# Will this change to a Trainium2 kernel pass its check?

The kernel runs 3 model parts in a row (nomic, lumina, bloom560) on the 8 cores of one Trainium2 chip. It is written with Tile and Bass and kept as a source tree under src/, which a build step joins into one file. The check builds it, runs it in the instruction-level simulator with the race detector on, and compares the outputs with a reference. The source before the change passes.

## The change

~~~diff
--- a/src/common/rope.py
+++ b/src/common/rope.py
@@ -3,27 +3,28 @@
     out = []
     for key, src in (("cos", cos), ("sin", sin)):
         nat = arena.tile(f"{tag}_{key}_nat", [P, tokens // P, 32], BF)
-        out.append(stream.load(nat, [(nat[:], src.rearrange("(t p) e -> p t e", p=P))], queue))
+        out.append(stream.load(nat, [(nat[:], src.rearrange("(p r) e -> p r e", p=P))], queue))
     return out
 def turn_tables(nc, arena, consts, tag, tables, pairs=False):
     out = []
     for key, nat in zip(("cos", "sin"), tables):
-        tiles = nat.shape[1]
-        wide = arena.tile(f"{tag}_{key}_wide", [P, tiles, P], BF)
+        near = nat.shape[1]
+        wide = arena.tile(f"{tag}_{key}_wide", [P, near, P], BF)
         if not pairs:
             dst = wide[:].rearrange("p t (r e) -> p t r e", e=32)
-            nc.scalar.copy(dst, nat[:].unsqueeze(2).to_broadcast([P, tiles, 4, 32]))
+            nc.scalar.copy(dst, nat[:].unsqueeze(2).to_broadcast([P, near, 4, 32]))
         else:
             for h in range(2):
                 dst = wide[:, :, h * 64 : h * 64 + 64].rearrange("p t (e r) -> p t e r", r=2)
-                nc.scalar.copy(dst, nat[:].unsqueeze(3).to_broadcast([P, tiles, 32, 2]))
-        table = arena.tile(f"{tag}_{key}", [P, tiles * P], BF)
-        for t0 in range(0, tiles, 8):
-            n = min(8, tiles - t0)
+                nc.scalar.copy(dst, nat[:].unsqueeze(3).to_broadcast([P, near, 32, 2]))
+        table = arena.tile(f"{tag}_{key}", [P, near * P], BF)
+        home = table[:].rearrange("q (p r) -> q r p", r=near)
+        for r0 in range(0, near, 8):
+            n = min(8, near - r0)
             ps = arena.bank("vec", [P, n, P], BF)
-            for t in range(n):
-                nc.tensor.transpose(ps[:, t, :], wide[:, t0 + t, :], consts.ident)
-            nc.vector.tensor_copy(table[:, t0 * P : (t0 + n) * P], ps[:].rearrange("p t n -> p (t n)"))
+            for r in range(n):
+                nc.tensor.transpose(ps[:, r, :], wide[:, r0 + r, :], consts.ident)
+            nc.vector.tensor_copy(home[:, r0 : r0 + n, :], ps[:])
         out.append(table)
     return out
 def turn(nc, arena, consts_turn, tag, raw, cos, sin, n):
--- a/src/lumina/plan.py
+++ b/src/lumina/plan.py
@@ -3,13 +3,13 @@
 from src.common.norm import row_bufs
 from src.lumina.config import BLOCK, CHUNKS, COLS, DIM, HALF_CHUNKS, HEADS, LAG, MOD_COLS, TILES, TOKENS
 BUFS = [
-    Buf("l_vec_rows", 256, "n.in", "n.in"),
-    Buf("l_vec", 24 * 4, "n.in", "l.qkv"),
+    Buf("l_vec_rows", 256, "n.att", "n.att"),
+    Buf("l_vec", 24 * 4, "n.att", "l.qkv"),
     *[Buf(f"l_{k}_nat", TILES * 32 * 2, "n.mix", "n.mix") for k in ("cos", "sin")],
     *[Buf(f"l_{k}_wide", TILES * 256, "n.mix", "n.mix") for k in ("cos", "sin")],
     *[Buf(f"l_{k}", TOKENS * 2, "n.mix", "n.mix") for k in ("cos", "sin")],
-    Buf("l_cond", CHUNKS * 2, "n.in", "n.att"),
-    Buf("l_wmod", 2 * 3 * MOD_COLS * 256, "n.in", "n.qkv"),
+    Buf("l_cond", CHUNKS * 2, "n.mix", "n.mix"),
+    Buf("l_wmod", 2 * 3 * MOD_COLS * 256, "n.in", "n.mix"),
     Buf("l_mymod", MOD_COLS * 4, "n.in", "n.mix"),
     Buf("l_modrow", 512, "n.in", "n.mix"),
     Buf("l_modrows", 512, "n.in", "n.ffn"),
--- a/src/nomic/inputs.py
+++ b/src/nomic/inputs.py
@@ -12,12 +12,12 @@
     return tiles
 def load_heads(arena, stream, ins):
     raw = arena.tile("n_wqkv", [P, 3, CHUNKS, 192], BF)
-    parts = [(raw[:, i], ins[f"nomic_w_{k}"].rearrange("(c p) n -> p c n", p=P)) for i, k in enumerate("qkv")]
+    parts = [(raw[:, i], ins[f"nomic_w_{k}"].rearrange("(p c) n -> p c n", p=P)) for i, k in enumerate("qkv")]
     return stream.load(raw, parts, "scalar")
 def turn_x(nc, arena, consts, tiles, xt, t):
     ps = arena.bank("xt", [P, CHUNKS, P], BF)
     for c in range(CHUNKS):
-        nc.tensor.transpose(ps[:, c, :], tiles[t][:, c * P : (c + 1) * P], consts.ident)
+        nc.tensor.transpose(ps[:, c, :], tiles[t][:, c::CHUNKS], consts.ident)
     project.evacuate(nc, t, xt[:, :, t * P : (t + 1) * P], ps[:])
 def select_heads(nc, consts, raw, sel, i):
     own = sel[:, i, :, 0:64]
--- a/src/nomic/mix.py
+++ b/src/nomic/mix.py
@@ -4,7 +4,8 @@
 def project_mix(nc, ps, mix, wo):
     for n0, n in ((0, 512), (512, 256)):
         for r in range(8):
-            nc.tensor.matmul(ps[:, n0 : n0 + n], mix[:, r, :], wo[:, r, n0 : n0 + n], start=r == 0, stop=r == 7)
+            last = nc.tensor.matmul(ps[:, n0 : n0 + n], mix[:, r, :], wo[:, r, n0 : n0 + n], start=r == 0, stop=r == 7)
+    return last
 def first_norm(nc, arena, consts, tag, ps, x, cols, rows):
     n = x.shape[0]
     z = arena.tile(tag + "_z", [n, DIM], F32)
--- a/src/nomic/plan.py
+++ b/src/nomic/plan.py
@@ -7,8 +7,8 @@
     Buf("n_xt", CHUNKS * TOKENS * 2, "n.in", "n.att"),
     Buf("n_own", DIM * 2, "n.att", "n.mix"),
     Buf("n_own_r", DIM * 2, "n.att", "n.rest"),
-    Buf("n_vec_rows", 256, "n.in", "n.in"),
-    Buf("n_vec", 12 * 4, "n.in", "n.rest"),
+    Buf("n_vec_rows", 256, "n.att", "n.att"),
+    Buf("n_vec", 12 * 4, "n.att", "n.rest"),
     *[Buf(f"n_row_{k}", DIM * 2, "n.att", "n.rest") for k in ("g_a", "b_a", "g_m", "b_m")],
     *[Buf(f"n_{k}_nat", TILES * 32 * 2, "n.in", "n.qkv") for k in ("cos", "sin")],
     *[Buf(f"n_{k}_wide", TILES * 256, "n.in", "n.qkv") for k in ("cos", "sin")],
--- a/src/nomic/qkv.py
+++ b/src/nomic/qkv.py
@@ -37,7 +37,7 @@
             out = self.q[1][0:64, at : at + n]
             self.nc.vector.tensor_scalar(out, self.both[64:128, lo : lo + n], mask[64:128, 0:1], None, ALU.mult)
             self.nc.vector.scalar_tensor_tensor(out, self.both[64:128, hi : hi + n], mask[64:128, 1:2], out, ALU.mult, ALU.add)
-    def run(self, tiles, raw, tables, between):
+    def run(self, tiles, raw, tables):
         turn = lambda span: [inputs.turn_x(self.nc, self.arena, self.consts, tiles, self.xt, t) for t in span]
         select = lambda i: inputs.select_heads(self.nc, self.consts, raw, self.sel, i)
         turn(range(4))
@@ -53,7 +53,6 @@
         self.project(1, 2)
         self.rotate(1, 1)
         self.project(0, 0)
-        between()
         self.rotate(1, 2)
         self.project(0, 1)
         self.rotate(0, 0)
--- a/src/schedule.py
+++ b/src/schedule.py
@@ -49,33 +49,34 @@
             tiles = n_inputs.load_x(nc, arena, stream, ins)
             raw = n_inputs.load_heads(arena, stream, ins)
             tables = n_inputs.load_tables(arena, stream, ins)
-            n_cols = n_inputs.load_columns(nc, arena, consts, ins)
-            l_vecs = l_mod.load_vectors(nc, arena, consts, ins)
             own_mod = l_mod.OwnPart(nc, arena, stream, ins)
             own_mod.load()
             wo = n_weights.out_page(stream, ins)
             pages = stream_mod.Pages(n_weights.mlp_pages(stream, ins))
             pages.load(8)
-            own_mod.load()
         with scope("n_qkv"), tc.manual_schedule(engines={ENG.PE, ENG.Activation, ENG.DVE}):
             heads = n_qkv.Heads(nc, arena, consts)
-            heads.run(tiles, raw, tables, lambda: own_mod.multiply(l_vecs, (0, 1)))
+            heads.run(tiles, raw, tables)
         with scope("n_in"):
             own, own_rest = n_inputs.load_own(nc, arena, consts, ins)
             n_rows = n_inputs.load_rows(nc, arena, ins)
+            n_cols = n_inputs.load_columns(nc, arena, consts, ins)
+            l_vecs = l_mod.load_vectors(nc, arena, consts, ins)
         with scope("n_att"):
             recv = n_attend.attend(nc, tc, arena, pipe, consts, heads.q, heads.k, heads.xt, heads.sel)
-        with scope("l_mod"):
-            own_mod.multiply(l_vecs, (2, 3))
-            every = own_mod.share(tc, consts, l_vecs)
         with scope("n_mix"):
             main, rest = recv[:, :, 0 : n_config.MAIN], recv[:, :, n_config.MAIN :]
             ps, ps_rest = arena.bank("acc6", [128, 1024]), arena.bank("r_acc", [n_config.REST, 1024])
             n_mix.project_mix(nc, ps, main, wo)
-            n_mix.project_mix(nc, ps_rest, rest, wo)
+            last = n_mix.project_mix(nc, ps_rest, rest, wo)
             blocks = pages.load()
             x1t, x1 = n_mix.first_norm(nc, arena, consts, "n", ps[:, : n_config.DIM], own[:], n_cols, n_rows)
             xr1t, xr1 = n_mix.first_norm(nc, arena, consts, "nr", ps_rest[:, : n_config.DIM], own_rest[:], n_cols, n_rows)
+        with scope("l_mod"), tc.issue_after(last.ins):
+            own_mod.multiply(l_vecs, (0, 1))
+            own_mod.load()
+            own_mod.multiply(l_vecs, (2, 3))
+            every = own_mod.share(tc, consts, l_vecs)
         with scope("n_ffn"):
             acc = arena.bank("acc6", [128, 1024])
             glu.run(nc, arena, "n", "n_glu", x1t, blocks, len(blocks), [(acc, slice(0, n_config.MAIN), 1)], n_config.DIM)
~~~

## Review

The diff moves the second own_mod.load and both own_mod.multiply calls to a place after n_mix, and it changes the live spans of l_cond, l_wmod and l_vec. Which Buf entries and phase names does src/lumina/plan.py hold around that hunk, and which tiles end in the phases where the moved calls now stand?

~~~text
$ cat -n src/lumina/plan.py | sed -n '1,60p'
1	from src.common import attention, glu
2	from src.common.arena import Buf
3	from src.common.norm import row_bufs
4	from src.lumina.config import BLOCK, CHUNKS, COLS, DIM, HALF_CHUNKS, HEADS, LAG, MOD_COLS, TILES, TOKENS
5	BUFS = [
6	    Buf("l_vec_rows", 256, "n.in", "n.in"),
7	    Buf("l_vec", 24 * 4, "n.in", "l.qkv"),
8	    *[Buf(f"l_{k}_nat", TILES * 32 * 2, "n.mix", "n.mix") for k in ("cos", "sin")],
9	    *[Buf(f"l_{k}_wide", TILES * 256, "n.mix", "n.mix") for k in ("cos", "sin")],
10	    *[Buf(f"l_{k}", TOKENS * 2, "n.mix", "n.mix") for k in ("cos", "sin")],
11	    Buf("l_cond", CHUNKS * 2, "n.in", "n.att"),
12	    Buf("l_wmod", 2 * 3 * MOD_COLS * 256, "n.in", "n.qkv"),
13	    Buf("l_mymod", MOD_COLS * 4, "n.in", "n.mix"),
14	    Buf("l_modrow", 512, "n.in", "n.mix"),
15	    Buf("l_modrows", 512, "n.in", "n.ffn"),
16	    Buf("l_mod", 72 * 4, "n.in", "l.ffn"),
17	    *[Buf(f"l_gate_{k}", DIM * 2, "n.ffn", "l.out") for k in "am"],
18	    Buf("l_scale1", 2 * CHUNKS * 4, "n.in", "l.ffn"),
19	    Buf("l_mod0b", CHUNKS * 2, "n.mix", "n.ln2"),
20	    Buf("l_mod0w", CHUNKS * 256, "n.mix", "n.ln2"),
21	    *[Buf(f"l_w{h}", HALF_CHUNKS * 3 * COLS * 2, "n.mix", "n.ln2") for h in range(2)],
22	    Buf("l_wf", HALF_CHUNKS * 3 * COLS * 2, "n.ffn", "l.att"),
23	    Buf("l_fold", 2 * 3 * COLS * 4, "n.mix", "n.ln2"),
24	    Buf("l_bqk", 3 * 4, "n.ffn", "l.qkv"),
25	    Buf("l_bv", COLS * 2, "n.ffn", "l.att"),
26	    Buf("l_hat", HALF_CHUNKS * BLOCK * 2, "l.in", "l.in"),
27	    Buf("l_xn", HALF_CHUNKS * BLOCK * 2, "l.in", "l.qkv"),
28	    Buf("l_xall", 8 * HALF_CHUNKS * BLOCK * 2, "l.in", "l.att"),
29	    *[Buf(f"l_{k}{i}", 512 * 2, "l.qkv", "l.qkv") for k in ("raw", "sq", "ta", "tb", "nrm") for i in range(2)],
30	    *[Buf(f"l_rms{i}", 512 * 4, "l.qkv", "l.qkv") for i in range(2)],
31	    *[Buf(f"l_{k}_{g}", TOKENS * 2, "n.mix", "l.qkv") for k in ("cos", "sin") for g in ("q", "k", "qk")],
32	    Buf("l_gains", 4 * 2, "n.mix", "n.mix"),
33	    Buf("l_swapped", 4 * 4, "n.mix", "n.mix"),
34	    Buf("l_eps", 4, "n.in", "l.qkv"),
35	    *[Buf(f"l_{k}{h}", TOKENS * 2, "l.qkv", "l.att") for k in "qk" for h in range(HEADS)],
36	    Buf("l_v", TILES * HEADS * 256, "l.att", "l.att"),
37	    *attention.bufs(Buf, "l", TOKENS, TOKENS, "l.att", "l.att"),
38	    *[Buf(f"l_send{i}", 8 * BLOCK * 2, "l.att", "l.mix") for i in range(3)],
39	    *[Buf(f"l_recv{i}", 8 * BLOCK * 2, "l.att", "l.mix") for i in range(2)],
40	    Buf("l_pair", 4 * BLOCK * 2, "l.mix", "l.mix"),
41	    Buf("l_x2", DIM * 4, "l.mix", "l.out"),
42	    Buf("l_hat2", DIM * 2, "l.mix", "l.mix"),
43	    Buf("l_h2", CHUNKS * BLOCK * 2, "l.mix", "l.ffn"),
44	    Buf("l_h2both", 2 * CHUNKS * BLOCK * 2, "l.mix", "l.ffn"),
45	    Buf("l_part", DIM * 2, "l.ffn", "l.out"),
46	    Buf("l_parts", DIM * 2, "l.ffn", "l.out"),
47	    Buf("l_y", DIM * 2, "l.ffn", "b.in"),
48	    Buf("l_first", 8 * 16 * 2, "l.out", "b.in"),
49	    *glu.bufs(Buf, "l", 2 * BLOCK, LAG, "l.ffn", "l.ffn"),
50	    *row_bufs(Buf, "l_ln", "l.in", "l.mix"),
51	]
~~~

Lines 11, 12 and 15 of src/lumina/plan.py show the spans before the change: l_cond from n.in to n.att, l_wmod from n.in to n.qkv, l_modrows from n.in to n.ffn. The diff puts l_cond in n.mix alone and ends l_wmod in n.mix. Following OwnPart from the diff: where are l_cond, l_wmod, own_mod, issue_after, load_vectors and the Arena class named in src?

~~~text
$ grep -rnE 'l_cond|l_wmod|OwnPart|own_mod|issue_after|def load_vectors|def load_columns|load_tables|turn_tables|class Arena|\.phase\(|STEPS|PHASES|class Stream|class Pages|l_vecs|load_columns' src
src/schedule.py:51:            tables = n_inputs.load_tables(arena, stream, ins)
src/schedule.py:52:            n_cols = n_inputs.load_columns(nc, arena, consts, ins)
src/schedule.py:53:            l_vecs = l_mod.load_vectors(nc, arena, consts, ins)
src/schedule.py:54:            own_mod = l_mod.OwnPart(nc, arena, stream, ins)
src/schedule.py:55:            own_mod.load()
src/schedule.py:59:            own_mod.load()
src/schedule.py:62:            heads.run(tiles, raw, tables, lambda: own_mod.multiply(l_vecs, (0, 1)))
src/schedule.py:69:            own_mod.multiply(l_vecs, (2, 3))
src/schedule.py:70:            every = own_mod.share(tc, consts, l_vecs)
src/schedule.py:83:            turns = l_tables.make(nc, arena, stream, consts, ins, l_vecs)
src/schedule.py:94:        with scope("n_rest"), tc.issue_after(last.ins):
src/common/arena.py:37:class Arena:
src/common/stream.py:5:class Stream:
src/common/stream.py:32:class Pages:
src/common/rope.py:2:def load_tables(arena, stream, tag, cos, sin, tokens, queue="sync"):
src/common/rope.py:8:def turn_tables(nc, arena, consts, tag, tables, pairs=False):
src/common/gather.py:13:        with self.tc.issue_after(pool.keepalive_nop([pool.lower_ap(behind)]).ins):
src/nomic/inputs.py:33:def load_tables(arena, stream, ins):
src/nomic/inputs.py:34:    return rope.load_tables(arena, stream, "n", ins["nomic_cos"], ins["nomic_sin"], TOKENS, "scalar")
src/nomic/inputs.py:35:def load_columns(nc, arena, consts, ins):
src/nomic/qkv.py:44:        self.cos, self.sin = rope.turn_tables(self.nc, self.arena, self.consts, "n", tables)
src/lumina/tables.py:6:    nat = rope.load_tables(arena, stream, "l", ins["lumina_cos"], ins["lumina_sin"], TOKENS)
src/lumina/tables.py:7:    cos, sin = rope.turn_tables(nc, arena, consts, "l", nat, pairs=True)
src/lumina/plan.py:11:    Buf("l_cond", CHUNKS * 2, "n.in", "n.att"),
src/lumina/plan.py:12:    Buf("l_wmod", 2 * 3 * MOD_COLS * 256, "n.in", "n.qkv"),
src/lumina/modulation.py:4:def load_vectors(nc, arena, consts, ins):
src/lumina/modulation.py:10:class OwnPart:
src/lumina/modulation.py:18:            w = self.arena.tile("l_wmod", [P, 3, MOD_COLS * P], BF, bufs=2)
src/lumina/modulation.py:23:            self.cond = self.arena.tile("l_cond", [P, CHUNKS], BF)
~~~

The grep answered: OwnPart is at src/lumina/modulation.py:10, l_wmod at line 18 with two slots, l_cond at line 23, and load_vectors at line 4. Following those lines: what do load, multiply and share do with the two slots, banks and the l_vecs operand?

~~~text
$ cat -n src/lumina/modulation.py | sed -n '1,70p'
1	from src.common import exchange, vectors
2	from src.common.kinds import ACT, ALU, BF, F32, P
3	from src.lumina.config import CHUNKS, DIM, GATE_A, GATE_M, MOD_COLS, SCALE_A, SCALE_M, SHIFT_A
4	def load_vectors(nc, arena, consts, ins):
5	    gq, gk = ins["lumina_g_qn"], ins["lumina_g_kn"]
6	    return vectors.columns(nc, arena, consts, "l_vec", [
7	        ("cond", ins["lumina_cond"].rearrange("a d -> (a d)")), ("b_mod", ins["lumina_b_mod"]),
8	        ("q", (gq, gq)), ("k", (gk, gk)), ("qk", (gq, gk)),
9	    ])
10	class OwnPart:
11	    def __init__(self, nc, arena, stream, ins):
12	        self.nc, self.arena, self.stream = nc, arena, stream
13	        self.src = ins["lumina_w_mod"].rearrange("(c p) n -> p c n", p=P)
14	        self.parts = []
15	    def load(self):
16	        for _ in range(2):
17	            c0 = 3 * len(self.parts)
18	            w = self.arena.tile("l_wmod", [P, 3, MOD_COLS * P], BF, bufs=2)
19	            self.parts.append(self.stream.load(w, [(w[:], self.src[:, c0 : c0 + 3, :])]))
20	    def multiply(self, vecs, parts):
21	        nc = self.nc
22	        if parts[0] == 0:
23	            self.cond = self.arena.tile("l_cond", [P, CHUNKS], BF)
24	            nc.scalar.activation(self.cond[:], vecs["cond"], ACT.Silu)
25	            self.ps = self.arena.bank("mod", [P, MOD_COLS])
26	        for i in parts:
27	            for m in range(MOD_COLS):
28	                for c in range(3):
29	                    k = 3 * i + c
30	                    nc.tensor.matmul(self.ps[:, m : m + 1], self.parts[i][:, c, m * P : (m + 1) * P], self.cond[:, k : k + 1],
31	                                     start=k == m == 0, stop=k == CHUNKS - 1 and m == MOD_COLS - 1)
32	    def share(self, tc, consts, vecs):
33	        nc, arena = self.nc, self.arena
34	        mine = arena.tile("l_mymod", [P, MOD_COLS], F32)
35	        nc.vector.tensor_tensor(mine[:], self.ps[:], vecs["b_mod"], ALU.add)
36	        turned = arena.bank("mod", [MOD_COLS, P])
37	        nc.tensor.transpose(turned[:], mine[:], consts.ident_f)
38	        row = arena.tile("l_modrow", [MOD_COLS, P], F32)
39	        nc.vector.tensor_copy(row[:], turned[:])
40	        every = nc.dram_tensor("l_mod_all", [8, MOD_COLS, P], F32)
41	        exchange.all_gather(tc, every[:, :, :], row[:], "R c p -> S R c p")
42	        return every.rearrange("r c p -> (r c) p")
43	def columns(nc, arena, consts, every):
44	    rows = arena.tile("l_modrows", [72, P], F32)
45	    nc.gpsimd.dma_start(out=rows[:], in_=every)
46	    ps = arena.bank("vec", [P, 72])
47	    nc.tensor.transpose(ps[:], rows[:], consts.ident_f[:72, :72])
48	    mod = arena.tile("l_mod", [P, 72], F32)
49	    nc.vector.tensor_copy(mod[:], ps[:])
50	    one = arena.tile("l_scale1", [P, 2, CHUNKS], F32)
51	    for i, at in enumerate((SCALE_A, SCALE_M)):
52	        nc.vector.tensor_scalar(one[:, i, :], mod[:, at : at + CHUNKS], 1.0, None, ALU.add)
53	    return mod, one[:, 0, :], one[:, 1, :]
54	def gates(nc, arena, every):
55	    out = []
56	    for key, at in (("a", GATE_A), ("m", GATE_M)):
57	        wide = arena.tile(f"l_gate_{key}", [P, DIM], BF)
58	        vec = every[at : at + CHUNKS, :].rearrange("c p -> (c p)")
59	        nc.gpsimd.dma_start(out=wide[:], in_=vec.partition_broadcast(P))
60	        out.append(wide)
61	    return out
62	def shift_low(nc, arena, mod):
63	    low = arena.tile("l_mod0b", [P, CHUNKS], BF)
64	    nc.vector.tensor_copy(low[:], mod[:, SHIFT_A : SHIFT_A + CHUNKS])
65	    wide = arena.tile("l_mod0w", [P, CHUNKS, P], BF)
66	    nc.scalar.copy(wide[:], low[:].unsqueeze(2).to_broadcast([P, CHUNKS, P]))
67	    return low, wide
~~~

Lines 15 to 19 and 26 to 31 of modulation.py show that parts 2 and 3 reuse the two l_wmod slots of parts 0 and 1, loaded through stream, and that matmuls read them. Following Stream from that grep: on which queue does load issue, and can pages.load, now ahead of the second own_mod.load, block it?

~~~text
$ cat -n src/common/stream.py | sed -n '1,60p'
1	from src.common.kinds import BF, P
2	PAGE = 12288
3	PAGES = 9
4	DEPTH = 12
5	class Stream:
6	    def __init__(self, tc, arena):
7	        self.tc, self.nc, self.arena = tc, tc.nc, arena
8	        self.sems = [tc.alloc_semaphore(f"load{i}") for i in range(DEPTH)]
9	        self.turn, self.behind = 0, []
10	    def load(self, tile, parts, queue="sync"):
11	        engine = getattr(self.nc, queue)
12	        sem = self.sems[self.turn % DEPTH]
13	        self.turn += 1
14	        with self.tc.tile_critical(done={(sem, 16 * len(parts)): [tile[:], *self.behind]}):
15	            if self.behind:
16	                engine.keepalive_nop([engine.lower_ap(ap) for ap in self.behind])
17	                self.behind = []
18	            for to, src in parts:
19	                engine.dma_start(out=to, in_=src).then_inc(sem, 16)
20	        return tile
21	    def hold(self, *aps):
22	        self.behind = list(aps)
23	    def blank(self):
24	        return self.arena.tile("page", [P, PAGE // 2], BF, bufs=PAGES)
25	    def page(self, *views):
26	        page, at, out = self.blank(), 0, []
27	        for (c, n), _ in views:
28	            out.append(page[:, at : at + c * n].rearrange("p (c n) -> p c n", c=c))
29	            at += c * n
30	        self.load(page, [(ap, src) for ap, (_, src) in zip(out, views)])
31	        return out
32	class Pages:
33	    def __init__(self, loads):
34	        self.loads, self.blocks, self.result = loads, [], None
35	    def load(self, n=None):
36	        while n is None or n > 0:
37	            try:
38	                got = next(self.loads)
39	            except StopIteration as end:
40	                self.result = end.value
41	                break
42	            if got is not None:
43	                self.blocks.append(got)
44	            n = None if n is None else n - 1
45	        return self.result
46	    def __getitem__(self, i):
47	        self.load(max(0, i + 1 - len(self.blocks)))
48	        return self.blocks[i]
~~~

Lines 10 to 20 of stream.py show that load defaults to the sync queue, rotates 12 semaphores and wraps its DMAs in tile_critical; lines 3 and 24 give nine page slots. Following the diff in src/schedule.py: which instructions stand before and after the new own_mod calls, and what uses pages, wo, l_vecs and every?

~~~text
$ cat -n src/schedule.py | sed -n '28,107p'
28	from src.nomic import config as n_config
29	from src.nomic import inputs as n_inputs
30	from src.nomic import mix as n_mix
31	from src.nomic import plan as n_plan
32	from src.nomic import qkv as n_qkv
33	from src.nomic import rest as n_rest
34	from src.nomic import weights as n_weights
35	PAGES = [Buf("page", stream_mod.PAGES * stream_mod.PAGE, "n.in", "l.ffn")]
36	def run(tc, ins, outs):
37	    nc = tc.nc
38	    scope = nc.named_scope
39	    with (
40	        tc.tile_pool(name="arena", bufs=1) as sbuf,
41	        tc.tile_pool(name="banks", bufs=1, space=bass.MemoryType.PSUM) as psum,
42	    ):
43	        bufs = consts_mod.BUFS + n_plan.BUFS + l_plan.BUFS + b_plan.BUFS + PAGES
44	        arena = Arena(tc, sbuf, psum, bufs, BANKS, STAGES)
45	        stream = stream_mod.Stream(tc, arena)
46	        consts = consts_mod.Consts(nc, arena)
47	        pipe = Pipe(tc, "att")
48	        with scope("n_in"):
49	            tiles = n_inputs.load_x(nc, arena, stream, ins)
50	            raw = n_inputs.load_heads(arena, stream, ins)
51	            tables = n_inputs.load_tables(arena, stream, ins)
52	            n_cols = n_inputs.load_columns(nc, arena, consts, ins)
53	            l_vecs = l_mod.load_vectors(nc, arena, consts, ins)
54	            own_mod = l_mod.OwnPart(nc, arena, stream, ins)
55	            own_mod.load()
56	            wo = n_weights.out_page(stream, ins)
57	            pages = stream_mod.Pages(n_weights.mlp_pages(stream, ins))
58	            pages.load(8)
59	            own_mod.load()
60	        with scope("n_qkv"), tc.manual_schedule(engines={ENG.PE, ENG.Activation, ENG.DVE}):
61	            heads = n_qkv.Heads(nc, arena, consts)
62	            heads.run(tiles, raw, tables, lambda: own_mod.multiply(l_vecs, (0, 1)))
63	        with scope("n_in"):
64	            own, own_rest = n_inputs.load_own(nc, arena, consts, ins)
65	            n_rows = n_inputs.load_rows(nc, arena, ins)
66	        with scope("n_att"):
67	            recv = n_attend.attend(nc, tc, arena, pipe, consts, heads.q, heads.k, heads.xt, heads.sel)
68	        with scope("l_mod"):
69	            own_mod.multiply(l_vecs, (2, 3))
70	            every = own_mod.share(tc, consts, l_vecs)
71	        with scope("n_mix"):
72	            main, rest = recv[:, :, 0 : n_config.MAIN], recv[:, :, n_config.MAIN :]
73	            ps, ps_rest = arena.bank("acc6", [128, 1024]), arena.bank("r_acc", [n_config.REST, 1024])
74	            n_mix.project_mix(nc, ps, main, wo)
75	            n_mix.project_mix(nc, ps_rest, rest, wo)
76	            blocks = pages.load()
77	            x1t, x1 = n_mix.first_norm(nc, arena, consts, "n", ps[:, : n_config.DIM], own[:], n_cols, n_rows)
78	            xr1t, xr1 = n_mix.first_norm(nc, arena, consts, "nr", ps_rest[:, : n_config.DIM], own_rest[:], n_cols, n_rows)
79	        with scope("n_ffn"):
80	            acc = arena.bank("acc6", [128, 1024])
81	            glu.run(nc, arena, "n", "n_glu", x1t, blocks, len(blocks), [(acc, slice(0, n_config.MAIN), 1)], n_config.DIM)
82	        with scope("l_ahead"):
83	            turns = l_tables.make(nc, arena, stream, consts, ins, l_vecs)
84	            mod, scale_a, scale_m = l_mod.columns(nc, arena, consts, every)
85	            gate_a, gate_m = l_mod.gates(nc, arena, every)
86	            halves = l_weights.load_qkv(stream, ins)
87	            wf, bias, bv = l_fold.fold(nc, arena, halves, scale_a, *l_mod.shift_low(nc, arena, mod))
88	        with scope("n_ln2"):
89	            y = arena.tile("n_y", [128, n_config.DIM], consts.ident.dtype)
90	            n_mix.last_norm(nc, arena, "n", acc[:, : n_config.DIM], x1, n_rows, y[:])
91	        with scope("l_in"):
92	            x, last = l_normed.normed_input(nc, tc, arena, consts, y)
93	            stream.hold(x[:])
94	        with scope("n_rest"), tc.issue_after(last.ins):
95	            y_rest = n_rest.run(nc, arena, consts, xr1t, xr1, blocks, n_rows)
96	        with scope("l_qkv"):
97	            q, k = l_qkv.Heads(nc, arena, pipe, consts, x, wf, bias, turns).run(tc)
98	        wo = l_weights.out_pages(stream, ins)
99	        pages = stream_mod.Pages(l_weights.mlp_pages(stream, ins))
100	        pages.load(1)
101	        cache = b_cache.Keys(arena, stream, ins["bloom560_k_past"])
102	        with scope("n_out"):
103	            for i, (t, first_row) in enumerate(((y, n_config.SKIP), (y_rest, 0))):
104	                part = Gather(tc, f"n_out_{i}", t, t.shape[0], n_config.DIM)
105	                part.run(outs[0][first_row : first_row + 8 * part.rows, :], consts.pid, x[:])
106	        with scope("l_att"):
107	            recv = l_attend.attend(nc, tc, arena, pipe, consts, q, k, x, wf, bv)
~~~

Schedule lines 66 to 81 show that before the change the l_mod work stood between attend and project_mix, that wo is read by project_mix at 74 and 75, and that blocks come from line 76. The diff puts the l_mod work after first_norm and before glu. Arena and BANKS appear at line 44, so arena.py is next: how do stages, byte placement, slot counts and bank tags decide sharing between l_cond, l_wmod, l_vec and other tiles?

~~~text
$ cat -n src/common/arena.py | sed -n '1,75p'
1	from typing import NamedTuple
2	from src.common.kinds import BANK, F32
3	class Buf(NamedTuple):
4	    name: str
5	    nbytes: int
6	    first: str
7	    last: str
8	class Banks(NamedTuple):
9	    first: int
10	    size: int
11	    slots: int
12	ORDERS = (
13	    lambda size, life: (-size,),
14	    lambda size, life: (-size * life,),
15	    lambda size, life: (-life, -size),
16	    lambda size, life: (-(size > 4096), -life, -size),
17	)
18	def layout(bufs, stages, limit):
19	    when = {s: i for i, s in enumerate(stages)}
20	    spans = [(b.name, -(-b.nbytes // 64) * 64, when[b.first], when[b.last]) for b in bufs]
21	    assert len({s[0] for s in spans}) == len(spans) and all(lo <= hi for _, _, lo, hi in spans)
22	    best, least = None, limit + 1
23	    for order in ORDERS:
24	        placed, top = [], 0
25	        for name, size, lo, hi in sorted(spans, key=lambda s: (order(s[1], s[3] - s[2] + 1), s)):
26	            spot = 0
27	            for start, end in sorted((s, s + n) for _, s, n, l, h in placed if l <= hi and h >= lo):
28	                if start - spot >= size:
29	                    break
30	                spot = max(spot, end)
31	            placed.append((name, spot, size, lo, hi))
32	            top = max(top, spot + size)
33	        if top < least:
34	            best, least = {name: spot for name, spot, *_ in placed}, top
35	    assert best is not None, f"the plan does not fit in {limit} bytes"
36	    return best
37	class Arena:
38	    def __init__(self, tc, sbuf, psum, bufs, banks, stages):
39	        self.tc, self.nc, self._sbuf, self._psum = tc, tc.nc, sbuf, psum
40	        self.at = layout(bufs, stages, tc.nc.sbuf_bytes_remaining - 1024)
41	        self.size = {b.name: b.nbytes for b in bufs}
42	        self.banks = banks
43	    def tile(self, name, shape, dtype, bufs=1):
44	        return self._sbuf.tile(list(shape), dtype, name=name, tag=name, bufs=bufs, offset=self.at[name])
45	    def bank(self, name, shape, dtype=F32):
46	        first, size, slots = self.banks[name]
47	        full = [*shape]
48	        return self._psum.tile(full, dtype, name=name, tag=f"{name}_{size}", bufs=slots, offset=first * BANK,
49	                               padded_shape=None)
~~~

Lines 22 to 31 and 43 to 49 of arena.py show that tiles may share bytes when their stages are disjoint, placed by explicit offset with no order named there. Following the diff's issue_after and the tile_critical of stream.py: where does lib define both, and where does it handle tiles with a fixed offset?

~~~text
$ grep -rnE 'def issue_after|def tile_critical|issue_after|def manual_schedule|def keepalive_nop|overlap|done: |offset=None|offset: int' lib/concourse
(library or docs, not printed)
~~~

The grep pointed to tile_rust.pyi line 128 for tile offsets and line 849 for tile_critical; no definition of issue_after was among the 40 lines. Following the diff's nomic plan hunk: which tiles of n.in to n.qkv can now share bytes with l_vec, n_vec, l_cond and the row tiles, and which n.mix or n.ffn tiles adjoin l_wmod?

~~~text
$ cat -n src/nomic/plan.py | sed -n '1,50p'
1	from src.common import attention, glu
2	from src.common.arena import Buf
3	from src.common.norm import row_bufs
4	from src.nomic.config import BLOCK, CHUNKS, DIM, HID_TILES, KEY_CHUNK, MAIN, REST, TILES, TOKENS
5	BUFS = [
6	    *[Buf(f"n_x{t}", 2 * DIM * 2, "n.in", "n.qkv") for t in range(0, TILES, 2)],
7	    Buf("n_xt", CHUNKS * TOKENS * 2, "n.in", "n.att"),
8	    Buf("n_own", DIM * 2, "n.att", "n.mix"),
9	    Buf("n_own_r", DIM * 2, "n.att", "n.rest"),
10	    Buf("n_vec_rows", 256, "n.in", "n.in"),
11	    Buf("n_vec", 12 * 4, "n.in", "n.rest"),
12	    *[Buf(f"n_row_{k}", DIM * 2, "n.att", "n.rest") for k in ("g_a", "b_a", "g_m", "b_m")],
13	    *[Buf(f"n_{k}_nat", TILES * 32 * 2, "n.in", "n.qkv") for k in ("cos", "sin")],
14	    *[Buf(f"n_{k}_wide", TILES * 256, "n.in", "n.qkv") for k in ("cos", "sin")],
15	    *[Buf(f"n_{k}", TOKENS * 2, "n.in", "n.qkv") for k in ("cos", "sin")],
16	    Buf("n_wqkv", 3 * CHUNKS * 192 * 2, "n.in", "n.qkv"),
17	    Buf("n_wsel", 3 * CHUNKS * 128 * 2, "n.in", "n.att"),
18	    *[Buf(f"n_{k}", 2 * 512 * 2, "n.qkv", "n.qkv") for k in ("raw", "ta", "tb")],
19	    Buf("n_qall", TOKENS * 2, "n.qkv", "n.qkv"),
20	    Buf("n_q0", TOKENS * 2, "n.qkv", "n.att"),
21	    Buf("n_q1", TOKENS, "n.qkv", "n.att"),
22	    Buf("n_k0", TOKENS * 2, "n.qkv", "n.att"),
23	    Buf("n_k1", TOKENS * 2, "n.qkv", "n.att"),
24	    Buf("n_v", TILES * 2 * 128 * 2, "n.att", "n.att"),
25	    *attention.bufs(Buf, "n", TOKENS, KEY_CHUNK, "n.att", "n.att"),
26	    *[Buf(f"n_send{i}", 8 * BLOCK * 2, "n.att", "n.mix") for i in range(2)],
27	    Buf("n_recv", 8 * BLOCK * 2, "n.att", "n.rest"),
28	    Buf("n_z", DIM * 4, "n.mix", "n.ln2"),
29	    Buf("n_hat", DIM * 2, "n.mix", "n.ln2"),
30	    Buf("n_x1t", CHUNKS * 256, "n.mix", "n.ffn"),
31	    Buf("n_x1", DIM * 4, "n.mix", "n.ln2"),
32	    Buf("n_y", DIM * 2, "n.ln2", "l.mix"),
33	    *glu.bufs(Buf, "n", MAIN, 1, "n.ffn", "n.ffn"),
34	    *row_bufs(Buf, "n_ln", "n.mix", "n.ln2"),
35	    Buf("nr_z", DIM * 4, "n.mix", "n.rest"),
36	    Buf("nr_hat", DIM * 2, "n.mix", "n.rest"),
37	    Buf("nr_x1t", CHUNKS * REST * 2, "n.mix", "n.rest"),
38	    Buf("nr_x1", DIM * 4, "n.mix", "n.rest"),
39	    Buf("nr_act", 2 * 8 * REST * 2, "n.rest", "n.rest"),
40	    Buf("nr_hid", HID_TILES * REST * 2, "n.rest", "n.rest"),
41	    Buf("nr_down", CHUNKS * REST * 4, "n.rest", "n.rest"),
42	    Buf("nr_y", DIM * 2, "n.rest", "l.qkv"),
43	    *row_bufs(Buf, "nr_ln", "n.mix", "n.rest"),
44	]
~~~

Plan lines 6 to 19 show that the tiles ending in n.qkv are inputs, rotary and q/k scratch. Lines 28 to 31 and 35 to 38 show n_z, nr_z and the tiles after them starting in n.mix beside the new l_cond span, so they cannot share. The earlier grep pointed to tile_rust.pyi line 849: does tile_critical's done count guard a semaphore that two loads share?

~~~text
$ cat -n lib/concourse/tile_rust.pyi | sed -n '820,899p'
(library or docs, not printed)
~~~

The stub shows the done argument, but those lines did not show how two loads sharing one counter are told apart, nor what issue_after does. Following the same names: what do the docs pages say on done counts, issue_after, and fixed offsets whose bytes another tile held?

~~~text
$ grep -rnE 'issue_after|done=|done counts|manual_schedule|offset=' docs
(library or docs, not printed)
~~~

The docs grep pointed to 02-tile.md lines 48, 147 and 556: the first write to a hand-placed tile is held until the tiles written before it on those bytes are no longer used, done counts are relative to section entry, and issue_after gives NoSync edges to the block's instructions on the named instruction's engine, except a collective's ready signals and possibly a critical section on several engines. Lines 22 to 35 of arena.py leave capacity open once l_wmod spans n.att and n.mix: which sizes, stages and banks fix that?

~~~text
$ grep -rnE '^ *(TOKENS|TILES|BLOCK|CHUNKS|COLS|DIM|HALF_CHUNKS|HEADS|MOD_COLS|MAIN|REST|KEY_CHUNK|LAG|STAGES|SKIP|HID|HID_TILES)\b.* = |[bB]uf\((f"\{|tag|"[^lnb]|name)|"(mod|acc6|r_acc|vec|xt)": |"n\.in", "|Banks\([0-9]|^STAGES|def (row_)?bufs' src
src/bloom560/config.py:1:TOKENS, DIM, CHUNKS = 16, 1024, 8
src/bloom560/config.py:2:HEADS, PAST, PARTS = 2, 512, 4
src/bloom560/config.py:3:HID_TILES = 4
src/schedule.py:35:PAGES = [Buf("page", stream_mod.PAGES * stream_mod.PAGE, "n.in", "l.ffn")]
src/banks.py:2:STAGES = ["n.in", "n.qkv", "n.att", "n.mix", "n.ffn", "n.ln2", "l.in", "n.rest", "l.qkv", "l.att", "l.mix", "l.ffn",
src/banks.py:5:    "xt": Banks(0, 1, 2), "qk": Banks(2, 1, 2), "turn": Banks(4, 1, 2),
src/banks.py:6:    "vec": Banks(7, 1, 1), "mod": Banks(6, 1, 1),
src/banks.py:8:    "score0": Banks(0, 2, 1), "score1": Banks(2, 2, 1), "st0": Banks(4, 1, 1), "st1": Banks(5, 1, 1),
src/banks.py:9:    "mix0": Banks(6, 1, 1), "mix1": Banks(7, 1, 1),
src/banks.py:10:    "acc6": Banks(0, 2, 1), "r_acc": Banks(2, 2, 1), "r_gate": Banks(4, 1, 1), "r_up": Banks(5, 1, 1), "turned": Banks(7, 1, 1),
src/banks.py:11:    "n_glu": Banks(5, 1, 2), "acc": Banks(0, 3, 1), "acc_other": Banks(3, 3, 1), "glu": Banks(6, 1, 2),
src/banks.py:12:    "kt": Banks(3, 1, 2), "bq": Banks(0, 1, 1), "bv": Banks(1, 1, 1), "bs": Banks(2, 1, 1), "bn": Banks(3, 1, 1),
src/banks.py:13:    "bt": Banks(4, 1, 1), "bm": Banks(5, 1, 1), "stat": Banks(6, 1, 2),
src/common/norm.py:29:def row_bufs(make, tag, first, last):
src/common/consts.py:17:    Buf("c_f32", 4 * P * 4, "n.in", "b.ffn"),
src/common/consts.py:18:    Buf("c_bf", 4 * P * 2, "n.in", "b.ffn"),
src/common/consts.py:19:    Buf("c_mask", 8, "n.in", "b.ffn"),
src/common/consts.py:20:    Buf("c_ones_f", P * 4, "n.in", "b.ffn"),
src/common/consts.py:21:    Buf("c_ones_b", P * 2, "n.in", "b.ffn"),
src/common/attention.py:137:def bufs(make, tag, nk, chunk, first, last):
src/common/glu.py:3:TILES = WIDE // P
src/common/glu.py:37:def bufs(make, tag, n, lag, first, last):
src/nomic/config.py:1:TOKENS, DIM, HIDDEN = 1280, 768, 3072
src/nomic/config.py:2:CHUNKS, TILES, HID_TILES = DIM // 128, TOKENS // 128, HIDDEN // 128
src/nomic/config.py:3:SKIP = 256
src/nomic/config.py:4:MAIN, REST = 128, 32
src/nomic/config.py:5:BLOCK = MAIN + REST
src/nomic/config.py:10:KEY_CHUNK = 640
src/nomic/plan.py:6:    *[Buf(f"n_x{t}", 2 * DIM * 2, "n.in", "n.qkv") for t in range(0, TILES, 2)],
src/nomic/plan.py:7:    Buf("n_xt", CHUNKS * TOKENS * 2, "n.in", "n.att"),
src/nomic/plan.py:10:    Buf("n_vec_rows", 256, "n.in", "n.in"),
src/nomic/plan.py:11:    Buf("n_vec", 12 * 4, "n.in", "n.rest"),
src/nomic/plan.py:13:    *[Buf(f"n_{k}_nat", TILES * 32 * 2, "n.in", "n.qkv") for k in ("cos", "sin")],
src/nomic/plan.py:14:    *[Buf(f"n_{k}_wide", TILES * 256, "n.in", "n.qkv") for k in ("cos", "sin")],
src/nomic/plan.py:15:    *[Buf(f"n_{k}", TOKENS * 2, "n.in", "n.qkv") for k in ("cos", "sin")],
src/nomic/plan.py:16:    Buf("n_wqkv", 3 * CHUNKS * 192 * 2, "n.in", "n.qkv"),
src/nomic/plan.py:17:    Buf("n_wsel", 3 * CHUNKS * 128 * 2, "n.in", "n.att"),
src/lumina/config.py:1:TOKENS, HALF_DIM, DIM, HIDDEN = 1024, 768, 1536, 4096
src/lumina/config.py:2:CHUNKS, HALF_CHUNKS, TILES = DIM // 128, HALF_DIM // 128, TOKENS // 128
src/lumina/config.py:3:HEADS, COLS = 3, 192
(54 lines in all)
~~~

The banks grep gave mod bank 6, shared with mix0 and n_glu, and the config sizes. From them the listed n.mix tiles, consts and pages sum to 207552 bytes with l_wmod's 13824, before row_bufs; the attention sizes stay unread. Following arena.py line 40: what does lib set for sbuf_bytes_remaining, the limit that decides whether this fits?

~~~text
$ grep -rnE 'sbuf_bytes_remaining|(SBUF|sbuf)[A-Za-z_]*(SIZE|size|BYTES|bytes)[A-Za-z_]*(:.*)? = |(192|208|224|207|206) ?\* ?1024|212992|196608|207872|212736' lib/concourse
(library or docs, not printed)
~~~

The lib grep did not show the byte limit behind sbuf_bytes_remaining, so capacity at n.mix stays open, as do row_bufs and the attention sizes. The other hazards were followed to arena.py, banks.py, stream.py and the docs; the attention and exchange bodies remain unread. The question left is whether the layout fits and the outputs agree.

## Verdict

1. The change permutes nomic contraction rows and table tokens, delays the column vectors, and moves own_mod.multiply, the second load and share behind project_mix.
2. Values: wqkv row p*CHUNKS+c meets column c::CHUNKS of x. Both tables load token p*near+r, and home stores it at that column. They agree; the attention code that receives xt and sel was not read.
3. Shared bytes: arena.py:22-31 overlaps tiles of disjoint stages. l_vec and n_vec start in n.att, l_cond lives in n.mix; each is first written after heads.run or attend in program order. 02-tile.md:48 says Tile adds waits for overlapping offsets.
4. PSUM: mod is bank 6, shared with mix0 and n_glu (banks.py:6-11). Its start-to-stop sequence is now between attend and glu, so Tile's waits likely cover both.
5. Queue: parts 2 and 3 wait for multiply (0, 1). Pages loaded at schedule.py:76 stand ahead; nine slots hold wo and eight pages, so the next likely waits for project_mix, which precedes. issue_after adds only NoSync edges on PE.
6. Counters: stream.py rotates 12; done values count from section entry (02-tile.md:147). all_gather was not read: open.
7. Weightiest: capacity. Listed n.mix tiles, consts and pages reach 207552 bytes including l_wmod's 13824, before row_bufs; the old n.qkv already needed 201600. The limit was not found, so this stays open, but likely fits.

Forecast: passes.

## The check

~~~text
tile_stack_nomic_lumina_bloom560.py: 44 modules, 1726 lines
Relative error of output 0 in the simulator: 3.898e-03
Relative error of output 1 in the simulator: 4.540e-03
Relative error of output 2 in the simulator: 5.905e-03
1 passed
~~~

## What the pass rests on

The verdict's run answered that the layout fits and outputs agree, at relative errors below 0.006. The span of l_wmod in src/lumina/plan.py up to n.mix is the candidate choice. The docs grep pointed to 02-tile.md lines 48 to 65: what happens when a tile's bytes are given to another tile before its last read?

~~~text
$ cat -n docs/trainium-docs/programming-models/02-tile.md | sed -n '44,68p'
(library or docs, not printed)
~~~

Lines 48 and 62 of 02-tile.md answered for hand-placed tiles: the first write of such a tile is held until every tile that was written before it and shares its bytes has been used for the last time, and the build ends in a deadlock message if one instruction has its input tile and its output tile on shared bytes. The banks grep placed bufs at attention.py:137, which nomic plan line 25 calls: which n.att tiles would be large enough to take l_wmod's bytes?

~~~text
$ cat -n src/common/attention.py | sed -n '100,150p'
100	            pipe.wait("tensor", made, *((self.free.get(("mix", i % 2)), self.values) if t == 0 else ()))
101	            last = nc.tensor.matmul(mix[:, : b.w], b.v(t), prob[:, t, : b.w], start=t == 0, stop=t == tiles - 1)
102	            if t < tiles - 1:
103	                take(mine, -(-len(mine) // (tiles - 1 - t)))
104	        self.free["prob", i % 2] = pipe.mark("tensor", last)
105	        store = self.inverse(i, b)
106	        take(later, 1)
107	        return store
108	    def inverse(self, i, b):
109	        nc, pipe = self.nc, self.pipe
110	        good, sums = halves(b.top)
111	        mix, inv = self.mix[i % 2], self.inv[i % 2]
112	        pipe.wait("scalar", self.free["prob", i % 2], self.free.get(("inv", i % 2)))
113	        pipe.wait("scalar", pipe.mark("scalar", nc.scalar.activation(inv[good, : b.w], mix[sums, : b.w], ACT.Ln)))
114	        made = pipe.mark("scalar", nc.scalar.activation(inv[good, : b.w], inv[good, : b.w], ACT.Exp, scale=-1.0))
115	        def store():
116	            pipe.wait("vector", made)
117	            last = pipe.mark("vector", b.store(nc.vector, mix[good, : b.w], inv[good, : b.w]))
118	            self.free["mix", i % 2] = self.free["inv", i % 2] = last
119	            self.stored[id(b.home)] = (b.home, last)
120	        return store
121	    def run(self, blocks, fillers):
122	        self.nc.scalar.preload_act_table_set(EXP_SET)
123	        self.values, after = None, None
124	        units = {i: self.score_units(i, b) for i, b in enumerate(blocks)}
125	        first = units.pop(0)
126	        for n in range(max(len(first), len(fillers))):
127	            if n < len(first):
128	                first[n]()
129	            if n < len(fillers):
130	                self.values = fillers[n](self, n)
131	        self.rows(0, blocks[0])
132	        for _ in range(min(LEAD, len(units[1]))):
133	            units[1].pop(0)()
134	        for i in range(len(blocks)):
135	            after = self.block(i, blocks, units, after)
136	        after()
137	def bufs(make, tag, nk, chunk, first, last):
138	    out = [make(f"{tag}_prob{i}", nk // P * 1024, first, last) for i in range(2)]
139	    out += [make(f"{tag}_inv{i}", 2048, first, last) for i in range(2)]
140	    out += [] if nk == chunk else [make(tag + "_neg", 8 * (nk // chunk) * 4, first, last)]
141	    return out + [make(tag + "_low", 16, first, last)]
~~~

Lines 137 to 141 of attention.py answered: with 1280 keys each n_prob tile has 1280 / 128 * 1024 = 10240 bytes in n.att, so those tiles are large. The change ends l_wmod (line 12 of src/lumina/plan.py) in n.mix, and in the changed schedule attend precedes multiply. Does restoring n.qkv alone make the compile stop on a cycle?

Ending l_wmod in n.mix keeps its 13824 bytes away from n.att tiles such as n_prob0 while attend runs. With n.qkv, layout may give those bytes to n_prob0. Its first write must then wait for the last use of parts 0 and 1, the matmuls of multiply (0, 1). Those are placed on PE behind the last matmul of project_mix, which needs the result of attend. The waits form a cycle, so the build should stop with a deadlock from Tile's scheduler.

~~~diff
--- a/src/lumina/plan.py
+++ b/src/lumina/plan.py
@@ -9,7 +9,7 @@
     *[Buf(f"l_{k}_wide", TILES * 256, "n.mix", "n.mix") for k in ("cos", "sin")],
     *[Buf(f"l_{k}", TOKENS * 2, "n.mix", "n.mix") for k in ("cos", "sin")],
     Buf("l_cond", CHUNKS * 2, "n.mix", "n.mix"),
-    Buf("l_wmod", 2 * 3 * MOD_COLS * 256, "n.in", "n.mix"),
+    Buf("l_wmod", 2 * 3 * MOD_COLS * 256, "n.in", "n.qkv"),
     Buf("l_mymod", MOD_COLS * 4, "n.in", "n.mix"),
     Buf("l_modrow", 512, "n.in", "n.mix"),
     Buf("l_modrows", 512, "n.in", "n.ffn"),
~~~

The build should stop with a deadlock of tile slots reported by Tile's scheduler, because attend's tiles on l_wmod's bytes wait for multiply (0, 1), which stands behind project_mix.

~~~text
tile_stack_nomic_lumina_bloom560.py: 44 modules, 1726 lines
E   concourse.bass_interp.DeadlockException: Deadlock detected!
E   Tile page_1107 (needed by I-6765, InstRemoteWaitInc from src/common/stream.py:14) is waiting for a slot of tag 'page' (without tag= or offset=, a tile's tag is its name) of pool 'arena' (bufs=9); all of that tag's slots are held by page_167, page_175, page_181, page_187, page_192, page_198, page_204, page_209, page_215.
E   Tile n_prob1_513 (needed by I-6748, InstRemoteWaitInc from src/nomic/attend.py:47) is waiting for a slot of tag 'n_prob1' (without tag= or offset=, a tile's tag is its name) of pool 'arena' (bufs=1); live tiles on the bytes of that tag's free slots: l_wmod_162.
E   Tile n_prob0_512 (needed by I-6747, InstRemoteWaitInc from src/nomic/attend.py:47) is waiting for a slot of tag 'n_prob0' (without tag= or offset=, a tile's tag is its name) of pool 'arena' (bufs=1); live tiles on the bytes of that tag's free slots: l_wmod_157, l_wmod_162.
E   Tile l_w0_1836 (needed by I-6790, InstRemoteWaitInc from src/common/stream.py:14) is waiting for a slot of tag 'l_w0' (without tag= or offset=, a tile's tag is its name) of pool 'arena' (bufs=1); live tiles on the bytes of that tag's free slots: n_xt_224.
E   Tile l_w1_1843 (needed by I-6795, InstRemoteWaitInc from src/common/stream.py:14) is waiting for a slot of tag 'l_w1' (without tag= or offset=, a tile's tag is its name) of pool 'arena' (bufs=1); live tiles on the bytes of that tag's free slots: n_xt_224.
E   Tile l_ta1_2492 (needed by I-6826, InstRemoteWaitInc from src/lumina/qkv.py:66) is waiting for a slot of tag 'l_ta1' (without tag= or offset=, a tile's tag is its name) of pool 'arena' (bufs=1); live tiles on the bytes of that tag's free slots: n_recv_1065.
E   Tile l_tb0_2493 (needed by I-6827, InstRemoteWaitInc from src/lumina/qkv.py:66) is waiting for a slot of tag 'l_tb0' (without tag= or offset=, a tile's tag is its name) of pool 'arena' (bufs=1); live tiles on the bytes of that tag's free slots: n_recv_1065.
E   Tile l_tb1_2494 (needed by I-6828, InstRemoteWaitInc from src/lumina/qkv.py:66) is waiting for a slot of tag 'l_tb1' (without tag= or offset=, a tile's tag is its name) of pool 'arena' (bufs=1); live tiles on the bytes of that tag's free slots: n_own_r_469.
E   Tile l_cond_1173 (needed by I-1174, InstActivation from src/lumina/modulation.py:24) is waiting for a slot of tag 'l_cond' (without tag= or offset=, a tile's tag is its name) of pool 'arena' (bufs=1); live tiles on the bytes of that tag's free slots: n_wsel_225.
E   Tile l_v_3324 (needed by I-3325, InstMemset from src/lumina/attend.py:30) is waiting for a slot of tag 'l_v' (without tag= or offset=, a tile's tag is its name) of pool 'arena' (bufs=1); live tiles on the bytes of that tag's free slots: n_row_b_a_474, n_row_b_m_478, n_row_g_a_472, n_row_g_m_476, n_vec_485.
E   If the tiles on a line above must be live at the same time, raise bufs= for their tag or give some of them another tag.
E   If tiles on the same bytes must be live at the same time, give one of them other bytes, for example with offset= or a larger ring window.
Core 0 deadlocked waiting for tile slot page_1107 (space=SB, bytes=1572864, tag=Some("page_arena_95")) in I-6765
Core 0 deadlocked waiting for tile slot n_prob1_513 (space=SB, bytes=1310720, tag=Some("n_prob1_arena_95")) in I-6748
Core 0 deadlocked waiting for tile slot n_prob0_512 (space=SB, bytes=1310720, tag=Some("n_prob0_arena_95")) in I-6747
Core 0 deadlocked waiting for tile slot l_w0_1836 (space=SB, bytes=884736, tag=Some("l_w0_arena_95")) in I-6790
Core 0 deadlocked waiting for tile slot l_w1_1843 (space=SB, bytes=884736, tag=Some("l_w1_arena_95")) in I-6795
Core 0 deadlocked waiting for tile slot l_ta1_2492 (space=SB, bytes=131072, tag=Some("l_ta1_arena_95")) in I-6826
Core 0 deadlocked waiting for tile slot l_tb0_2493 (space=SB, bytes=131072, tag=Some("l_tb0_arena_95")) in I-6827
Core 0 deadlocked waiting for tile slot l_tb1_2494 (space=SB, bytes=131072, tag=Some("l_tb1_arena_95")) in I-6828
Core 0 deadlocked waiting for tile slot l_cond_1173 (space=SB, bytes=4096, tag=Some("l_cond_arena_95")) in I-1174
Core 0 deadlocked waiting for tile slot l_v_3324 (space=SB, bytes=786432, tag=Some("l_v_arena_95")) in I-3325
Core 0 deadlocked waiting for tile slot l_v_3324 (space=SB, bytes=786432, tag=Some("l_v_arena_95")) in I-3326
Core 0 deadlocked waiting for tile slot l_v_3324 (space=SB, bytes=786432, tag=Some("l_v_arena_95")) in I-3327
(cores stuck: [0]; every core's waits and its program are in check.log)
1 failed
~~~

## Why

The pass rests on the longer l_wmod span in src/lumina/plan.py. It keeps those bytes from n_prob0 and n_prob1 while attend runs; multiply (0, 1), which reads l_wmod, now stands behind project_mix's last matmul, and project_mix reads what attend returns. Restoring n.qkv alone stopped the build in Tile's scheduler: n_prob0 waited on l_wmod_157 and l_wmod_162, n_prob1 on l_wmod_162. That run does not separate issue_after from the written order or from l_cond's wait on n_wsel, nor does it isolate the rope, wqkv or vector changes. In these runs l_wmod ending in n.qkv failed with its multiplies behind project_mix and held ending in n.mix, while before the change the n.qkv span held with those multiplies written before project_mix and outside any issue_after block.

Read before the verdict: src/lumina/plan.py:1-60, src/lumina/modulation.py:1-70, src/common/stream.py:1-60, src/schedule.py:28-107, src/common/arena.py:1-75, src/nomic/plan.py:1-50, lib/concourse/tile_rust.pyi:820-899.
